# Will this change to a Trainium2 kernel pass its check?

The kernel runs 3 model parts in a row (whispd, granmoe, helium) on the 8 cores of one Trainium2 chip. It is written with Tile and Bass and kept as a source tree under src/, which a build step joins into one file. The check builds it, runs it in the instruction-level simulator with the race detector on, and compares the outputs with a reference. The source before the change passes.

## The change

~~~diff
--- a/src/schedule.py
+++ b/src/schedule.py
@@ -44,12 +44,9 @@
     cross_kv.turned(k, 0, index)
     cross_kv.lifted(k, 0)
     norms.first_gains(k)
+    qkv.seed(k)
+    biases.keys(k)
     norms.turn_in(k)
-    qkv.seed(k)
-    wait(k, k.pe, ("vec.values", 48))
-    for n in (0, 1):
-        biases.emit(k, n)
-        biases.copied(k, n)
     qkv.queries(k, index)
     qkv.keys(k, index)
     cross_kv.product_keys(k, 0, index)
@@ -60,9 +57,10 @@
     self_attn.scores(k)
     cross_kv.keys_copied(k, 0)
     self_attn.maxima(k)
-    consts.below_keys(k, 0, 6)
+    consts.below_keys(k, 0, 3)
     qkv.values(k, index)
     self_attn.rows(k)
+    biases.values(k)
     self_attn.shift(k)
     cross_kv.product_keys(k, 1, index)
     self_attn.mix(k)
@@ -84,11 +82,11 @@
         cross_kv.product_values(k, i, index)
         cross_kv.values_copied(k, i)
         if i == 2:
-            consts.below_keys(k, 6, 9)
+            consts.below_keys(k, 3, 7)
             out_proj.seed_x(k, index)
         if i == 3:
             cross_kv.piece(k, 0)
-            consts.below_keys(k, 9, 12)
+            consts.below_keys(k, 7, 12)
     norms.other_gains(k)
 def cross_attention(k, index):
     t = k.t
@@ -96,18 +94,19 @@
     cross_kv.product_values(k, 5, index)
     cross_q.seed(k)
     wait(k, k.pe, ("kv.vals", 5))
-    warm.spin(k, NORM, bank=3)
+    warm.spin(k, 6, bank=3)
     norms.before_cross(k)
     cross_kv.keys_copied(k, 5)
     cross_kv.values_copied(k, 5)
     cross_kv.piece(k, 1)
     cross_q.emit(k, index)
-    out_proj.seed_bias(k)
-    cross_attn.emit(k)
+    wait(k, k.pe, ("kv.keys", 10))
+    warm.spin(k, 8, bank=5)
+    cross_attn.emit(k, lambda: out_proj.seed_bias(k))
     cross_attn.finish(k)
     out_proj.gather(k, "heads2", t.mix_t2, t.mix_all2, ("cross.mix_t", 1))
     mlp.seed(k)
-    warm.spin(k, 18, bank=3)
+    warm.spin(k, 36, bank=3)
     granmoe_tokens.gain(k)
     fold.expert(k, 0, index)
     consts.emit_folds(k)
--- a/src/whispd/biases.py
+++ b/src/whispd/biases.py
@@ -2,19 +2,25 @@
 from src.common.matmul import row
 from src.common.order import wait
 from src.whispd.config import B_CK, B_CV, B_K, B_V, E
-def emit(k, n):
-    t, bank, ones = k.t, k.ps[(5, 6)[n]], k.t.ones
-    first_k, first_v = ((B_CK, B_CV), (B_K, B_V))[n]
-    for h in range(3):
-        at = E if h == 1 else 0
-        row(k.pe, bank[at : at + E, 192 + h : 193 + h], t.rows[0:1, first_k + h * E : first_k + h * E + E], ones[0:1, 0:1], opens=h < 2)
-    row(k.pe, bank[:, 0:192], ones[0:1, 0:128], t.rows[0:1, first_v : first_v + 192], opens=True).then_inc(k.sem("bias.pe"), 1)
-def copied(k, n):
-    t, bank = k.t, k.ps[(5, 6)[n]]
-    wait(k, k.dve, ("bias.pe", n + 1))
-    k.dve.tensor_copy(out=t.k_bias[0:E, n, 0:3:2], in_=bank[0:E, 192:195:2]).then_inc(k.sem("bias.dve"), 1)
-    k.dve.tensor_copy(out=t.k_bias[E : 2 * E, n, 1:2], in_=bank[E : 2 * E, 193:194]).then_inc(k.sem("bias.dve"), 1)
-    k.dve.tensor_copy(out=t.v_bias[:, n, :], in_=bank[:, 0:192]).then_inc(k.sem("bias.dve"), 1)
+def keys(k):
+    t, dve, bank = k.t, k.dve, k.ps[6]
+    for n, first in enumerate((B_CK, B_K)):
+        for h in range(3):
+            at, column = E if h == 1 else 0, 3 * n + h
+            last = row(k.pe, bank[at : at + E, column : column + 1], t.rows[0:1, first + h * E : first + h * E + E], t.ones[0:1, 0:1], opens=column < 2)
+    last.then_inc(k.sem("bias.pe"), 1)
+    wait(k, dve, ("bias.pe", 1))
+    by_head = bank[:, 0:6].rearrange("e (n h) -> e n h", n=2)
+    for some, heads in ((slice(0, E), slice(0, 3, 2)), (slice(E, 2 * E), slice(1, 2))):
+        dve.tensor_copy(out=t.k_bias[some, :, heads], in_=by_head[some, :, heads]).then_inc(k.sem("bias.dve"), 1)
+def values(k):
+    t, bank = k.t, k.ps[6]
+    wait(k, k.pe, ("vec.values", 48), ("bias.dve", 2))
+    for n, first in enumerate((B_CV, B_V)):
+        last = row(k.pe, bank[:, 192 * n : 192 * n + 192], t.ones[0:1, 0:128], t.rows[0:1, first : first + 192], opens=n == 0)
+    last.then_inc(k.sem("bias.pe"), 1)
+    wait(k, k.dve, ("bias.pe", 2))
+    k.dve.tensor_copy(out=t.v_bias[:].rearrange("p n v -> p (n v)"), in_=bank[:, 0:384]).then_inc(k.sem("bias.dve"), 1)
 def keys_out(k, out, bank, n, width, sem):
     t, dve = k.t, k.dve
     both = bank[0:E, 0 : 2 * width].rearrange("e (h r) -> e h r", h=2)
--- a/src/whispd/cross_attn.py
+++ b/src/whispd/cross_attn.py
@@ -1,5 +1,5 @@
 from concourse import mybir
-from src.common import exchange, softmax
+from src.common import exchange, softmax, warm
 from src.common.kinds import FREE
 from src.common.matmul import chain
 from src.common.order import wait
@@ -53,9 +53,13 @@
         last = chain(k.pe, k.ps[6][0:ROWS, h * WIDE : h * WIDE + WIDE], [(t.probs_c[:, h, i, :], values(t, i)[:, h, :])], opens=h == 0 and i == 0)
     if h == HEADS - 1:
         last.then_inc(k.sem("cross.pv"), 1)
-def emit(k):
+def emit(k, beside):
     for n in range(7):
         scores(k, n)
+        if n == 1:
+            beside()
+        if 1 < n < 6:
+            warm.spin(k, 4, bank=5)
     max_row(k, 0)
     row_copy(k, 0)
     shifted(k, 0, 0)
--- a/src/whispd/cross_kv.py
+++ b/src/whispd/cross_kv.py
@@ -24,7 +24,8 @@
     t, ps, mem_t = k.t, k.ps[5 + i % 2], k.t.mem_t[:, i % 2]
     if i == 0:
         need(k, k.pe, index, "wck.0")
-        wait(k, k.pe, ("bias.dve", 6))
+    if i == 1:
+        wait(k, k.pe, ("bias.dve", 3))
     wait(k, k.pe, ("kv.keys", max(2 * i - 2, 0)), ("kv.mem_t", i + 1))
     for n, (out, cols) in enumerate(pair_and_third(ps, 128)):
         last = chain(k.pe, out, [(t.wck[:, c, cols], mem_t[:, c, :]) for c in range(6)], opens=n == 0)
@@ -36,7 +37,7 @@
     wait(k, k.pe, ("kv.vals", max(i - 1, 0)))
     chain(k.pe, k.ps[VALUES[i]][:, 0:192], [(mem_t[:, c, :], t.wcv[:, c, :]) for c in range(6)], opens=True).then_inc(k.sem("kv.pv"), 1)
 def keys_copied(k, i):
-    wait(k, k.dve, ("kv.pk", i + 1), ("bias.dve", 3))
+    wait(k, k.dve, ("kv.pk", i + 1), ("bias.dve", 2))
     biases.keys_out(k, k.t.keys_c[0:E, i], k.ps[5 + i % 2], 0, 128, k.sem("kv.keys"))
 def values_copied(k, i):
     wait(k, k.act, ("kv.pv", i + 1))
--- a/src/whispd/qkv.py
+++ b/src/whispd/qkv.py
@@ -27,7 +27,7 @@
     k.act.copy(out=t.queries[0:E, 1, :], in_=bank[E : 2 * E, mine]).then_inc(act, 1)
 def keys(k, index):
     _products(k, index, 2, "wk", True)
-    wait(k, k.dve, ("qkv.pe", 2), ("bias.dve", 6))
+    wait(k, k.dve, ("qkv.pe", 2), ("bias.dve", 2))
     biases.keys_out(k, k.t.keys[0:E], k.ps[2], 1, 192, k.sem("qkv.dve"))
 def values(k, index):
     t, pe, bank = k.t, k.pe, k.ps[3]
--- a/src/whispd/self_attn.py
+++ b/src/whispd/self_attn.py
@@ -55,7 +55,7 @@
         for h in range(HEADS):
             last = chain(pe, ps[5][0:ROWS, h * WIDE : h * WIDE + WIDE], [(t.probs[:, j, h * 96 : h * 96 + 96], t.values[:, j, h, :])], opens=j == 0 and h == 0)
     last.then_inc(done, 1)
-    k.dve.wait_ge(done, 6)
+    wait(k, k.dve, ("self.pe", 6), ("bias.dve", 3))
     mixed = ps[5][0:ROWS, 0 : HEADS * WIDE].rearrange("q (h e) -> q h e", h=HEADS)
     softmax.divide(k.dve, t.mixed[:].rearrange("q (h e) -> q h e", h=HEADS), mixed, t.inverse[:], k.sem("self.dve"), 2, t.v_bias[0:ROWS, 1, :])
 def turned(k):
~~~

## Review

Inside src/schedule.py the diff moves the calls for bias rows and qkv.seed and changes or adds warm spins. What is the order of calls around its hunks, and what stands ahead of biases.keys and biases.values?

~~~text
$ cat -n src/schedule.py | sed -n '20,99p'
20	    settle(k)
21	def enter(k, every):
22	    stream.issue(k, every, 0, 1)
23	    vectors.fetch(k, k.sp, "gain", loads.group(k, "gain"))
24	    stream.issue(k, every, 1)
25	    tables.logs(k)
26	    k.locate()
27	    vectors.fetch(k, k.pool, "keys", loads.group(k, "keys"))
28	    consts.emit(k)
29	    vectors.fetch(k, k.pool, "values", loads.group(k, "values"))
30	    exchange.meet(k)
31	    for name in ("cross", "mlp"):
32	        vectors.fetch(k, k.pool, name, loads.group(k, name))
33	    vectors.fetch(k, k.pool, "granmoe", granmoe_loads.vectors(k))
34	    vectors.fetch(k, k.pool, "helium", helium_loads.vectors(k))
35	def whispd(k, index):
36	    self_attention(k, index)
37	    cross_attention(k, index)
38	    feed_forward(k, index)
39	def self_attention(k, index):
40	    t = k.t
41	    wait(k, k.pe, ("consts.pool", 1), ("consts.dve", 2))
42	    norms.statistics(k, index)
43	    norms.normalize(k)
44	    cross_kv.turned(k, 0, index)
45	    cross_kv.lifted(k, 0)
46	    norms.first_gains(k)
47	    norms.turn_in(k)
48	    qkv.seed(k)
49	    wait(k, k.pe, ("vec.values", 48))
50	    for n in (0, 1):
51	        biases.emit(k, n)
52	        biases.copied(k, n)
53	    qkv.queries(k, index)
54	    qkv.keys(k, index)
55	    cross_kv.product_keys(k, 0, index)
56	    cross_kv.product_values(k, 0, index)
57	    cross_kv.values_copied(k, 0)
58	    cross_kv.turned(k, 1, index)
59	    cross_kv.lifted(k, 1)
60	    self_attn.scores(k)
61	    cross_kv.keys_copied(k, 0)
62	    self_attn.maxima(k)
63	    consts.below_keys(k, 0, 6)
64	    qkv.values(k, index)
65	    self_attn.rows(k)
66	    self_attn.shift(k)
67	    cross_kv.product_keys(k, 1, index)
68	    self_attn.mix(k)
69	    cross_kv.turned(k, 2, index)
70	    cross_kv.lifted(k, 2)
71	    cross_kv.product_values(k, 1, index)
72	    cross_kv.values_copied(k, 1)
73	    self_attn.turned(k)
74	    cross_kv.keys_copied(k, 1)
75	    out_proj.gather(k, "heads", t.mix_t, t.mix_all, ("self.dve", 7))
76	    source_tiles(k, index)
77	    out_proj.project(k, "heads", index, "wo", 2, t.mix_all)
78	def source_tiles(k, index):
79	    for i in range(2, 5):
80	        cross_kv.turned(k, i + 1, index)
81	        cross_kv.lifted(k, i + 1)
82	        cross_kv.product_keys(k, i, index)
83	        cross_kv.keys_copied(k, i)
84	        cross_kv.product_values(k, i, index)
85	        cross_kv.values_copied(k, i)
86	        if i == 2:
87	            consts.below_keys(k, 6, 9)
88	            out_proj.seed_x(k, index)
89	        if i == 3:
90	            cross_kv.piece(k, 0)
91	            consts.below_keys(k, 9, 12)
92	    norms.other_gains(k)
93	def cross_attention(k, index):
94	    t = k.t
95	    cross_kv.product_keys(k, 5, index)
96	    cross_kv.product_values(k, 5, index)
97	    cross_q.seed(k)
98	    wait(k, k.pe, ("kv.vals", 5))
99	    warm.spin(k, NORM, bank=3)
~~~

The order is now known: biases.keys lands after norms.first_gains at line 46, and biases.values after self_attn.rows at line 65, before product_keys for tile 1 at line 67. From the cross_kv hunks: which banks, waits and increments do product_keys, keys_copied, product_values and the other functions of src/whispd/cross_kv.py use?

~~~text
$ cat -n src/whispd/cross_kv.py | sed -n '1,75p'
1	from src.common import exchange
2	from src.common.matmul import chain
3	from src.common.order import wait
4	from src.common.stream import need
5	from src.common.transpose import turn
6	from src.whispd import biases
7	from src.whispd.config import E, HEADS, WIDE
8	from src.whispd.qkv import pair_and_third
9	OWN = 6
10	PIECES = ((0, 4), (4, 6))
11	VALUES = (3, 2, 3, 2, 3, 7)
12	def values(t, i):
13	    return t.values_c[:, i, 0 : HEADS * WIDE].rearrange("p (h e) -> p h e", h=HEADS)
14	def turned(k, i, index):
15	    t = k.t
16	    need(k, k.pe, index, f"mem.{(0, 1, 1, 3, 3, 3)[i]}")
17	    wait(k, k.pe, ("kv.mem_t", i))
18	    turn(k.pe, [(k.pb[7][:, c * 128 : c * 128 + 128], t.mem[:, i, c:768:6]) for c in range(6)], t.ident).then_inc(k.sem("kv.turned"), 1)
19	def lifted(k, i):
20	    t = k.t
21	    wait(k, k.act, ("kv.turned", i + 1), ("kv.pv", max(i - 1, 0)))
22	    k.act.copy(out=t.mem_t[:, i % 2], in_=k.pb[7][:, 0:768].rearrange("p (c r) -> p c r", c=6)).then_inc(k.sem("kv.mem_t"), 1)
23	def product_keys(k, i, index):
24	    t, ps, mem_t = k.t, k.ps[5 + i % 2], k.t.mem_t[:, i % 2]
25	    if i == 0:
26	        need(k, k.pe, index, "wck.0")
27	        wait(k, k.pe, ("bias.dve", 6))
28	    wait(k, k.pe, ("kv.keys", max(2 * i - 2, 0)), ("kv.mem_t", i + 1))
29	    for n, (out, cols) in enumerate(pair_and_third(ps, 128)):
30	        last = chain(k.pe, out, [(t.wck[:, c, cols], mem_t[:, c, :]) for c in range(6)], opens=n == 0)
31	    last.then_inc(k.sem("kv.pk"), 1)
32	def product_values(k, i, index):
33	    t, mem_t = k.t, k.t.mem_t[:, i % 2]
34	    if i == 0:
35	        need(k, k.pe, index, "wcv.0")
36	    wait(k, k.pe, ("kv.vals", max(i - 1, 0)))
37	    chain(k.pe, k.ps[VALUES[i]][:, 0:192], [(mem_t[:, c, :], t.wcv[:, c, :]) for c in range(6)], opens=True).then_inc(k.sem("kv.pv"), 1)
38	def keys_copied(k, i):
39	    wait(k, k.dve, ("kv.pk", i + 1), ("bias.dve", 3))
40	    biases.keys_out(k, k.t.keys_c[0:E, i], k.ps[5 + i % 2], 0, 128, k.sem("kv.keys"))
41	def values_copied(k, i):
42	    wait(k, k.act, ("kv.pv", i + 1))
43	    by_head = k.ps[VALUES[i]][:, 0:192].rearrange("r (h e) -> r h e", h=HEADS)
44	    k.act.copy(out=values(k.t, i)[:, :, 0:E], in_=by_head).then_inc(k.sem("kv.vals"), 1)
45	def piece(k, n):
46	    t, (lo, hi) = k.t, PIECES[n]
47	    wait(k, k.pool, ("kv.keys", 2 * hi), ("kv.vals", hi))
48	    flat = lambda ap: ap.rearrange("p i h e -> p (i h e)")
49	    exchange.across_halves(k, f"kv.in{n}", [
50	        (flat(t.keys_c[0:E, OWN + lo : OWN + hi]), flat(t.keys_c[0:E, lo:hi])),
51	        tuple(t.values_c[:, a + lo : a + hi].rearrange("p i w -> p (i w)") for a in (OWN, 0)),
52	    ])
~~~

product_keys for tile i writes bank 5+i%2, and its kv.keys threshold of 2i-2 covers tiles up to i-2, so kv.keys 10 covers tiles 0 to 4 if each adds 2. Open hazards: banks 5 and 6 in self-attention, bias counts, v_bias read times, bank 5 under the warm spins, order cycles. From the hunk in src/whispd/self_attn.py: which banks and waits do scores, rows, shift and mix use around biases.values?

~~~text
$ cat -n src/whispd/self_attn.py | sed -n '1,80p'
1	from src.common import softmax
2	from src.common.kinds import ds
3	from src.common.matmul import chain
4	from src.common.order import wait
5	from src.common.transpose import turn
6	from src.whispd.config import E, HEADS, ROWS, SCALE, WIDE
7	SHIFTED = (4, 2)
8	def scores(k):
9	    t, ps, pe = k.t, k.ps, k.pe
10	    ident = t.ident[0:ROWS, 0:ROWS]
11	    wait(k, pe, ("consts.pool", 3), ("consts.dve", 3), ("qkv.act", 2), ("qkv.dve", 2))
12	    for bank, heads in ((4, (0, 1)), (2, (2,))):
13	        n = len(heads)
14	        wide = t.mask[:, ds(k.at.pe_mask, 192)].rearrange("q (o r) -> q o r", o=1).broadcast_to([ROWS, n, 192])
15	        chain(pe, ps[bank][0:ROWS, 0 : n * 192].rearrange("q (h r) -> q h r", h=n), [(ident, wide)], opens=True)
16	        for i, h in enumerate(heads):
17	            last = chain(pe, ps[bank][0:ROWS, i * 192 : i * 192 + 192], [(t.queries[:, h, :], t.keys[:, h, :])])
18	        last.then_inc(k.sem("self.pe"), 1)
19	def maxima(k):
20	    t, ps = k.t, k.ps
21	    done, dve = k.sem("self.pe"), k.sem("self.dve")
22	    k.dve.wait_ge(done, 1)
23	    softmax.negated_max(k.dve, t.neg[:, 0:2], ps[4][0:ROWS, 0:384].rearrange("q (h r) -> q h r", h=2)).then_inc(dve, 1)
24	    k.dve.wait_ge(done, 2)
25	    softmax.negated_max(k.dve, t.neg[:, 2:3], ps[2][0:ROWS, 0:192]).then_inc(dve, 1)
26	def rows(k):
27	    t, ps, pe = k.t, k.ps, k.pe
28	    done = k.sem("self.pe")
29	    wait(k, pe, ("kv.keys", 2), ("self.dve", 2))
30	    for h in range(HEADS):
31	        last = softmax.max_row(pe, ps[5][E : E + 1, h * 96 : h * 96 + 96], t.neg[:, h : h + 1], t.ident)
32	    last.then_inc(done, 1)
33	    k.act.wait_ge(done, 3)
34	    k.act.copy(out=t.queries[E : E + 1], in_=ps[5][E : E + 1, 0:288].rearrange("e (h q) -> e h q", h=3)).then_inc(k.sem("self.act"), 1)
35	def shift(k):
36	    t, ps, pe = k.t, k.ps, k.pe
37	    done = k.sem("self.pe")
38	    strip = t.mask_t[:].rearrange("r j q -> r (j q)")
39	    for j, bank in enumerate(SHIFTED):
40	        hidden = strip[:, ds(k.at.pe_mask + 96 * j, 96)].rearrange("r (o q) -> r o q", o=1).broadcast_to([ROWS, HEADS, 96])
41	        chain(pe, ps[bank][0:ROWS, 0:288].rearrange("r (h q) -> r h q", h=3), [(t.ident[0:ROWS, 0:ROWS], hidden)], opens=True)
42	    wait(k, pe, ("self.act", 1))
43	    for j, bank in enumerate(SHIFTED):
44	        for h in range(HEADS):
45	            last = chain(pe, ps[bank][0:ROWS, h * 96 : h * 96 + 96], [(t.keys[:, h, j * 96 : j * 96 + 96], t.queries[:, h, :])])
46	        last.then_inc(done, 1)
47	        k.act.wait_ge(done, 4 + j)
48	        softmax.weights(k.act, t.probs[:, j, :], ps[bank][0:ROWS, 0:288], SCALE).then_inc(k.sem("self.act"), 1)
49	def mix(k):
50	    t, ps, pe = k.t, k.ps, k.pe
51	    done = k.sem("self.pe")
52	    wait(k, pe, ("qkv.act", 3))
53	    for j in range(2):
54	        wait(k, pe, ("self.act", 2 + j))
55	        for h in range(HEADS):
56	            last = chain(pe, ps[5][0:ROWS, h * WIDE : h * WIDE + WIDE], [(t.probs[:, j, h * 96 : h * 96 + 96], t.values[:, j, h, :])], opens=j == 0 and h == 0)
57	    last.then_inc(done, 1)
58	    k.dve.wait_ge(done, 6)
59	    mixed = ps[5][0:ROWS, 0 : HEADS * WIDE].rearrange("q (h e) -> q h e", h=HEADS)
60	    softmax.divide(k.dve, t.mixed[:].rearrange("q (h e) -> q h e", h=HEADS), mixed, t.inverse[:], k.sem("self.dve"), 2, t.v_bias[0:ROWS, 1, :])
61	def turned(k):
62	    t, done = k.t, k.sem("self.pe")
63	    wait(k, k.pe, ("self.dve", 6))
64	    turn(k.pe, [(k.pb[4][0:32, j * 96 : j * 96 + 96], t.mixed[:, j:192:6]) for j in range(6)], t.ident).then_inc(done, 1)
65	    k.dve.wait_ge(done, 7)
66	    k.dve.tensor_copy(out=t.mix_t[:], in_=k.pb[4][0:32, 0:576]).then_inc(k.sem("self.dve"), 1)
~~~

The order of cross_kv around product_keys is known, but cross-attention is not yet seen. From the hunk in src/whispd/cross_attn.py: which banks do scores(k, 0) to scores(k, 6) and the later steps use, which kv.keys and other waits stand in them, and what could meet the warm spins in bank 5?

~~~text
$ cat -n src/whispd/cross_attn.py | sed -n '1,80p'
1	from concourse import mybir
2	from src.common import exchange, softmax
3	from src.common.kinds import FREE
4	from src.common.matmul import chain
5	from src.common.order import wait
6	from src.common.transpose import turn
7	from src.whispd.config import E, HEADS, ROWS, SCALE, TILES, WIDE
8	from src.whispd.cross_kv import values
9	ROUNDS = 3
10	ORDER = ((0, 0), (0, 1), (1, 0), (1, 1), (0, 2), (1, 2), (2, 0), (2, 1), (2, 2))
11	RING = 2
12	SHIFTED = (5, 7)
13	def scores(k, n):
14	    t, (h, j) = k.t, ORDER[n]
15	    bank = k.ps[2 + n % RING]
16	    if n < ORDER.index((0, j)) + 1:
17	        wait(k, k.pe, *(((("cq.act", 2), ("kv.keys", 8), ("consts.below", 12)), (("kv.keys", 12),), ())[j]))
18	        if j:
19	            exchange.landed(k, k.pe, f"kv.in{j - 1}", 2 * exchange.EACH)
20	    if n >= RING:
21	        wait(k, k.pe, ("cross.max", n - RING + 1))
22	    chain(k.pe, bank[0:ROWS, :].rearrange("q (i r) -> q i r", i=4), [(t.queries_c[:, h, :], t.keys_c[:, 4 * j : 4 * j + 4, h, :])], opens=True).then_inc(k.sem("cross.s"), 1)
23	    k.dve.wait_ge(k.sem("cross.s"), n + 1)
24	    at = ROUNDS * h + j
25	    softmax.negated_max(k.dve, t.neg9[:, at : at + 1], bank[0:ROWS, :]).then_inc(k.sem("cross.max"), 1)
26	    if j == ROUNDS - 1:
27	        k.dve.wait_ge(k.sem("cross.max"), n + 1)
28	        k.dve.tensor_reduce(out=t.neg[:, h : h + 1], in_=t.neg9[:, 3 * h : 3 * h + 3], axis=FREE, op=mybir.AluOpType.min).then_inc(k.sem("cross.min"), 1)
29	def max_row(k, h):
30	    t = k.t
31	    wait(k, k.pe, ("cross.min", h + 1), ("cross.row", h))
32	    src = k.ps[4][E : E + 1, h * 96 : h * 96 + 96]
33	    softmax.max_row(k.pe, src, t.neg[:, h : h + 1], t.ident).then_inc(k.sem("cross.r"), 1)
34	def row_copy(k, h):
35	    k.act.wait_ge(k.sem("cross.r"), h + 1)
36	    k.act.copy(out=k.t.queries_c[E : E + 1, h, :], in_=k.ps[4][E : E + 1, h * 96 : h * 96 + 96]).then_inc(k.sem("cross.row"), 1)
37	def shifted(k, h, j):
38	    t, u = k.t, ROUNDS * h + j
39	    bank = k.ps[SHIFTED[u % 2]]
40	    wait(k, k.pe, ("cross.exp", u - 1) if u >= 2 else ("kv.vals", 6))
41	    wait(k, k.pe, ("cross.row", h + 1))
42	    for i in range(4):
43	        last = k.pe.matmul(bank[:, i * 96 : i * 96 + 96], lhsT=t.keys_c[:, 4 * j + i, h, :], rhs=t.queries_c[:, h, :], start=i == 0, stop=True, skip_group_check=True)
44	    last.then_inc(k.sem("cross.st"), 1)
45	    k.act.wait_ge(k.sem("cross.st"), u + 1)
46	    out = t.probs_c[:, h, 4 * j : 4 * j + 4, :]
47	    softmax.weights(k.act, out, bank[:, 0:384].rearrange("r (i q) -> r i q", i=4), SCALE).then_inc(k.sem("cross.exp"), 1)
48	def mix(k, h):
49	    t = k.t
50	    for i in range(TILES):
51	        if i % 4 == 0:
52	            wait(k, k.pe, ("cross.exp", ROUNDS * h + i // 4 + 1))
53	        last = chain(k.pe, k.ps[6][0:ROWS, h * WIDE : h * WIDE + WIDE], [(t.probs_c[:, h, i, :], values(t, i)[:, h, :])], opens=h == 0 and i == 0)
54	    if h == HEADS - 1:
55	        last.then_inc(k.sem("cross.pv"), 1)
56	def emit(k):
57	    for n in range(7):
58	        scores(k, n)
59	    max_row(k, 0)
60	    row_copy(k, 0)
61	    shifted(k, 0, 0)
62	    scores(k, 7)
63	    max_row(k, 1)
64	    row_copy(k, 1)
65	    shifted(k, 0, 1)
66	    scores(k, 8)
67	    shifted(k, 0, 2)
68	    shifted(k, 1, 0)
69	    mix(k, 0)
70	    shifted(k, 1, 1)
71	    shifted(k, 1, 2)
72	    max_row(k, 2)
73	    row_copy(k, 2)
74	    mix(k, 1)
75	    for j in range(ROUNDS):
76	        shifted(k, 2, j)
77	    mix(k, 2)
78	def finish(k):
79	    t = k.t
80	    wait(k, k.dve, ("cross.pv", 1))
~~~

self_attn.rows waits kv.keys 2 at line 29, mix writes bank 5 at line 56, and cross_attn scores write banks 2 and 3 while shifted uses banks 5 and 7. From the diff hunk of src/whispd/biases.py: what are the bank accesses of the old emit and of keys_out, who reads k_bias, and which shape do v_bias rows have?

~~~text
$ cat -n src/whispd/biases.py | sed -n '1,40p'
1	from src.common.kinds import ADD
2	from src.common.matmul import row
3	from src.common.order import wait
4	from src.whispd.config import B_CK, B_CV, B_K, B_V, E
5	def emit(k, n):
6	    t, bank, ones = k.t, k.ps[(5, 6)[n]], k.t.ones
7	    first_k, first_v = ((B_CK, B_CV), (B_K, B_V))[n]
8	    for h in range(3):
9	        at = E if h == 1 else 0
10	        row(k.pe, bank[at : at + E, 192 + h : 193 + h], t.rows[0:1, first_k + h * E : first_k + h * E + E], ones[0:1, 0:1], opens=h < 2)
11	    row(k.pe, bank[:, 0:192], ones[0:1, 0:128], t.rows[0:1, first_v : first_v + 192], opens=True).then_inc(k.sem("bias.pe"), 1)
12	def copied(k, n):
13	    t, bank = k.t, k.ps[(5, 6)[n]]
14	    wait(k, k.dve, ("bias.pe", n + 1))
15	    k.dve.tensor_copy(out=t.k_bias[0:E, n, 0:3:2], in_=bank[0:E, 192:195:2]).then_inc(k.sem("bias.dve"), 1)
16	    k.dve.tensor_copy(out=t.k_bias[E : 2 * E, n, 1:2], in_=bank[E : 2 * E, 193:194]).then_inc(k.sem("bias.dve"), 1)
17	    k.dve.tensor_copy(out=t.v_bias[:, n, :], in_=bank[:, 0:192]).then_inc(k.sem("bias.dve"), 1)
18	def keys_out(k, out, bank, n, width, sem):
19	    t, dve = k.t, k.dve
20	    both = bank[0:E, 0 : 2 * width].rearrange("e (h r) -> e h r", h=2)
21	    wide = t.k_bias[0:E, n, 0:3:2].rearrange("e (h o) -> e h o", o=1).broadcast_to([E, 2, width])
22	    dve.tensor_tensor(out=out[:, 0:3:2, :], in0=both, in1=wide, op=ADD).then_inc(sem, 1)
23	    dve.tensor_scalar(out=out[:, 1, :], in0=bank[E : 2 * E, 0:width], scalar1=t.k_bias[E : 2 * E, n, 1:2], scalar2=None, op0=ADD).then_inc(sem, 1)
~~~

The new functions of the diff use bias.pe, bias.dve, vec.values, k_bias, v_bias, t.rows and the B_ offsets, and the diff alone need not show every other user. Which lines of src/ set or read each, which define seed_bias, seed and below_keys, and in which vector group does each bias lie?

~~~text
$ grep -rnE 'bias\.(dve|pe)|[kv]_bias|\bB_C?[KV]\b|vec\.(values|keys)|def (seed_bias|seed|seed_x|below_keys|spin|first_gains|fetch|group|row)\b|"(keys|values)"|consts\.below' src
src/schedule.py:27:    vectors.fetch(k, k.pool, "keys", loads.group(k, "keys"))
src/schedule.py:29:    vectors.fetch(k, k.pool, "values", loads.group(k, "values"))
src/schedule.py:49:    wait(k, k.pe, ("vec.values", 48))
src/schedule.py:63:    consts.below_keys(k, 0, 6)
src/schedule.py:87:            consts.below_keys(k, 6, 9)
src/schedule.py:91:            consts.below_keys(k, 9, 12)
src/common/warm.py:1:def spin(k, count, bank=7):
src/common/consts.py:25:def below_keys(k, lo, hi):
src/common/consts.py:26:    k.dve.memset(k.t.keys_c[64:128, lo:hi], 1.0).then_inc(k.sem("consts.below"), hi - lo)
src/common/vectors.py:1:def fetch(k, engine, group, rows):
src/common/matmul.py:6:def row(pe, out, ones, bias, opens=False):
src/whispd/cross_attn.py:17:        wait(k, k.pe, *(((("cq.act", 2), ("kv.keys", 8), ("consts.below", 12)), (("kv.keys", 12),), ())[j]))
src/whispd/cross_attn.py:82:    softmax.divide(k.dve, t.mixed[:].rearrange("q (h e) -> q h e", h=HEADS), mixed, t.inverse[:], k.sem("cross.div"), 0, t.v_bias[0:ROWS, 0, :])
src/whispd/cross_q.py:7:def seed(k):
src/whispd/cross_kv.py:27:        wait(k, k.pe, ("bias.dve", 6))
src/whispd/cross_kv.py:39:    wait(k, k.dve, ("kv.pk", i + 1), ("bias.dve", 3))
src/whispd/config.py:5:B_Q, B_K, B_V, B_CQ, B_CK, B_CV = (192 * i for i in range(6))
src/whispd/mlp.py:9:def seed(k):
src/whispd/biases.py:4:from src.whispd.config import B_CK, B_CV, B_K, B_V, E
src/whispd/biases.py:7:    first_k, first_v = ((B_CK, B_CV), (B_K, B_V))[n]
src/whispd/biases.py:11:    row(k.pe, bank[:, 0:192], ones[0:1, 0:128], t.rows[0:1, first_v : first_v + 192], opens=True).then_inc(k.sem("bias.pe"), 1)
src/whispd/biases.py:14:    wait(k, k.dve, ("bias.pe", n + 1))
src/whispd/biases.py:15:    k.dve.tensor_copy(out=t.k_bias[0:E, n, 0:3:2], in_=bank[0:E, 192:195:2]).then_inc(k.sem("bias.dve"), 1)
src/whispd/biases.py:16:    k.dve.tensor_copy(out=t.k_bias[E : 2 * E, n, 1:2], in_=bank[E : 2 * E, 193:194]).then_inc(k.sem("bias.dve"), 1)
src/whispd/biases.py:17:    k.dve.tensor_copy(out=t.v_bias[:, n, :], in_=bank[:, 0:192]).then_inc(k.sem("bias.dve"), 1)
src/whispd/biases.py:21:    wide = t.k_bias[0:E, n, 0:3:2].rearrange("e (h o) -> e h o", o=1).broadcast_to([E, 2, width])
src/whispd/biases.py:23:    dve.tensor_scalar(out=out[:, 1, :], in0=bank[E : 2 * E, 0:width], scalar1=t.k_bias[E : 2 * E, n, 1:2], scalar2=None, op0=ADD).then_inc(sem, 1)
src/whispd/plan.py:21:    ("k_bias", [128, 2, 3], F32),
src/whispd/plan.py:22:    ("v_bias", [128, 2, 192], BF16),
src/whispd/plan.py:36:    ("keys", [128, 3, 192], BF16),
src/whispd/plan.py:37:    ("values", [96, 2, 3, 65], BF16),
src/whispd/self_attn.py:60:    softmax.divide(k.dve, t.mixed[:].rearrange("q (h e) -> q h e", h=HEADS), mixed, t.inverse[:], k.sem("self.dve"), 2, t.v_bias[0:ROWS, 1, :])
src/whispd/out_proj.py:8:def seed_x(k, index):
src/whispd/out_proj.py:10:    wait(k, k.pe, ("vec.values", 48))
src/whispd/out_proj.py:16:def seed_bias(k):
src/whispd/loads.py:5:ROWS = {"b_q": c.B_Q, "b_k": c.B_K, "b_v": c.B_V, "b_o": c.B_O, "b_ck": c.B_CK, "b_cv": c.B_CV, "b_cq": c.B_CQ, "b_co": c.B_CO, "b_up": c.B_UP, "b_down": c.B_DOWN}
src/whispd/loads.py:13:    "keys": ("b_q", "b_ck", "b_k"),
src/whispd/loads.py:14:    "values": ("b_cv", "b_v", "b_o"),
src/whispd/loads.py:18:def group(k, name):
src/whispd/qkv.py:9:def seed(k):
(43 lines in all)
~~~

plan.py holds both bias tiles; readers of v_bias are self_attn.py:60 and cross_attn.py:82, and loads.py:13 puts b_q, b_ck and b_k in the group keys. The wait of product_keys(0) on bias.dve 6 is gone. Which lines of src/whispd, src/common and src/schedule.py address banks 0 to 7 or wait on a vec semaphore?

~~~text
$ grep -rnE '(whispd/[a-z_]+|common/[a-z_]+)?.*(\b(ps|pb)\[|bank=[0-9]|vec\.)' src
src/schedule.py:49:    wait(k, k.pe, ("vec.values", 48))
src/schedule.py:99:    warm.spin(k, NORM, bank=3)
src/schedule.py:110:    warm.spin(k, 18, bank=3)
src/schedule.py:117:    warm.spin(k, NORM, bank=3)
src/schedule.py:140:    warm.spin(k, 16, bank=3)
src/schedule.py:143:    warm.spin(k, 16, bank=4)
src/schedule.py:154:    warm.spin(k, 12, bank=7)
src/common/warm.py:1:def spin(k, count, bank=7):
src/common/warm.py:3:        k.pe.matmul(k.ps[bank][:, 0:128], lhsT=k.t.ident[:], rhs=k.t.ident[:], start=True, stop=True, skip_group_check=True)
src/common/vectors.py:3:        engine.dma_start(out=out, in_=src).then_inc(k.sem(f"vec.{group}"), 16)
src/common/prenorm.py:40:            dst = k.pb[bank + part]
src/common/prenorm.py:46:        src = k.pb[bank][:, c * rows : (c + 1) * rows]
src/common/prenorm.py:50:        src = k.pb[bank + 1][:, (c - 3) * rows : (c - 2) * rows]
src/whispd/cross_attn.py:15:    bank = k.ps[2 + n % RING]
src/whispd/cross_attn.py:32:    src = k.ps[4][E : E + 1, h * 96 : h * 96 + 96]
src/whispd/cross_attn.py:36:    k.act.copy(out=k.t.queries_c[E : E + 1, h, :], in_=k.ps[4][E : E + 1, h * 96 : h * 96 + 96]).then_inc(k.sem("cross.row"), 1)
src/whispd/cross_attn.py:39:    bank = k.ps[SHIFTED[u % 2]]
src/whispd/cross_attn.py:53:        last = chain(k.pe, k.ps[6][0:ROWS, h * WIDE : h * WIDE + WIDE], [(t.probs_c[:, h, i, :], values(t, i)[:, h, :])], opens=h == 0 and i == 0)
src/whispd/cross_attn.py:81:    mixed = k.ps[6][0:ROWS, 0 : HEADS * WIDE].rearrange("q (h e) -> q h e", h=HEADS)
src/whispd/cross_attn.py:84:    turn(k.pe, [(k.pb[2][0:32, j * 96 : j * 96 + 96], t.mixed[:, j:192:6]) for j in range(6)], t.ident).then_inc(k.sem("cross.turned"), 1)
src/whispd/cross_attn.py:86:    k.dve.tensor_copy(out=t.mix_t2[:], in_=k.pb[2][0:32, 0:576]).then_inc(k.sem("cross.mix_t"), 1)
src/whispd/cross_q.py:8:    wait(k, k.pe, ("vec.cross", 48), ("self.dve", 7))
src/whispd/cross_q.py:9:    for i, (out, cols) in enumerate(pair_and_third(k.ps[4], 96)):
src/whispd/cross_q.py:12:    t, ps = k.t, k.ps[4]
src/whispd/cross_q.py:21:    k.act.copy(out=t.queries_c[0:E, 0:3:2, :], in_=ps[0:E, 0:192].rearrange("e (h q) -> e h q", h=2)).then_inc(k.sem("cq.act"), 1)
src/whispd/cross_q.py:22:    k.act.copy(out=t.queries_c[0:E, 1, :], in_=ps[E : 2 * E, 0:96]).then_inc(k.sem("cq.act"), 1)
src/whispd/cross_kv.py:18:    turn(k.pe, [(k.pb[7][:, c * 128 : c * 128 + 128], t.mem[:, i, c:768:6]) for c in range(6)], t.ident).then_inc(k.sem("kv.turned"), 1)
src/whispd/cross_kv.py:22:    k.act.copy(out=t.mem_t[:, i % 2], in_=k.pb[7][:, 0:768].rearrange("p (c r) -> p c r", c=6)).then_inc(k.sem("kv.mem_t"), 1)
src/whispd/cross_kv.py:24:    t, ps, mem_t = k.t, k.ps[5 + i % 2], k.t.mem_t[:, i % 2]
src/whispd/cross_kv.py:37:    chain(k.pe, k.ps[VALUES[i]][:, 0:192], [(mem_t[:, c, :], t.wcv[:, c, :]) for c in range(6)], opens=True).then_inc(k.sem("kv.pv"), 1)
src/whispd/cross_kv.py:40:    biases.keys_out(k, k.t.keys_c[0:E, i], k.ps[5 + i % 2], 0, 128, k.sem("kv.keys"))
src/whispd/cross_kv.py:43:    by_head = k.ps[VALUES[i]][:, 0:192].rearrange("r (h e) -> r h e", h=HEADS)
src/whispd/handover.py:23:    warm.spin(k, 14, bank=4)
src/whispd/handover.py:27:        chain(k.pe, k.ps[2 + bank][0:OWN, 0 : hi - lo], [(t.fold24[:], t.slices[:, lo:hi])], opens=True).then_inc(k.sem("hand.pe"), 1)
src/whispd/handover.py:29:    k.act.copy(out=t.own[:, 0:512], in_=k.ps[2][0:OWN, :]).then_inc(k.sem("hand.act"), 1)
src/whispd/handover.py:31:    k.dve.tensor_copy(out=t.own[:, 512:768], in_=k.ps[3][0:OWN, 0:256]).then_inc(k.sem("hand.dve"), 1)
src/whispd/mlp.py:14:        row(k.pe, k.ps[6 + bank][0:ROWS, 0 : hi - lo], t.quarter[0:1, 0:96], t.rows[0:1, B_DOWN + lo : B_DOWN + hi], opens=True)
src/whispd/mlp.py:16:    return k.ps[4 + m // 3][:, m % 3 * 96 : m % 3 * 96 + 96]
src/whispd/mlp.py:31:        k.act.activation(out=t.hid_t[:, 3 * i : 3 * i + 3, :], in_=k.ps[4 + i][:, 0:288].rearrange("f (m q) -> f m q", m=3), func=FN.Gelu_apprx_tanh).then_inc(k.sem("mlp.act"), 1)
src/whispd/mlp.py:35:        k.act.mul(k.t.quarter_x[:, lo:hi], k.ps[bank][0:ROWS, 0 : hi - lo], 0.25).then_inc(k.sem("mlp.quarter"), 1)
(118 lines in all)
~~~

The diff now puts qkv.seed and biases.keys between norms.first_gains and norms.turn_in. src/whispd/qkv.py has seed at line 9: does it wait for the vector group keys, which bank does it open, and which waits do queries, keys and values of that file hold on the PE and DVE?

~~~text
$ cat -n src/whispd/qkv.py | sed -n '1,50p'
1	from src.common.kinds import ds
2	from src.common.matmul import chain, row
3	from src.common.order import wait
4	from src.common.stream import need
5	from src.whispd import biases
6	from src.whispd.config import B_Q, E, ROWS
7	def pair_and_third(bank, n):
8	    return ((bank[:, 0:n], slice(0, 2 * E)), (bank[0:E, n : 2 * n], slice(2 * E, 3 * E)))
9	def seed(k):
10	    wait(k, k.pe, ("vec.keys", 48))
11	    for i, (out, cols) in enumerate(pair_and_third(k.ps[4], 192)):
12	        row(k.pe, out, k.t.rows[0:1, B_Q + cols.start : B_Q + cols.stop], k.t.ones[0:1, 0:192], opens=i == 0)
13	def _products(k, index, bank, name, opens):
14	    t, pe = k.t, k.pe
15	    need(k, pe, index, name + ".0")
16	    for i, (out, cols) in enumerate(pair_and_third(k.ps[bank], 192)):
17	        last = chain(pe, out, [(getattr(t, name)[:, c, cols], t.h_t[:, c, :]) for c in range(6)], opens=opens and i == 0)
18	    last.then_inc(k.sem("qkv.pe"), 1)
19	def queries(k, index):
20	    t, act, bank = k.t, k.sem("qkv.act"), k.ps[4]
21	    wait(k, k.pe, ("ln_a.lo", 3), ("ln_a.hi", 3))
22	    _products(k, index, 4, "wq", False)
23	    k.act.wait_ge(k.sem("qkv.pe"), 1)
24	    mine = ds(k.at.act_rows, 96)
25	    both = bank[0:E, 0:384].rearrange("e (h q) -> e h q", h=2)
26	    k.act.copy(out=t.queries[0:E, 0:3:2, :], in_=both[:, :, mine]).then_inc(act, 1)
27	    k.act.copy(out=t.queries[0:E, 1, :], in_=bank[E : 2 * E, mine]).then_inc(act, 1)
28	def keys(k, index):
29	    _products(k, index, 2, "wk", True)
30	    wait(k, k.dve, ("qkv.pe", 2), ("bias.dve", 6))
31	    biases.keys_out(k, k.t.keys[0:E], k.ps[2], 1, 192, k.sem("qkv.dve"))
32	def values(k, index):
33	    t, pe, bank = k.t, k.pe, k.ps[3]
34	    need(k, pe, index, "wv.0")
35	    wait(k, pe, ("kv.vals", 1))
36	    for j in range(2):
37	        last = chain(pe, bank[0:ROWS, j * 192 : j * 192 + 192], [(t.h_t[:, c, j * 96 : j * 96 + 96], t.wv[:, c, :]) for c in range(6)], opens=j == 0)
38	    last.then_inc(k.sem("qkv.pe"), 1)
39	    k.act.wait_ge(k.sem("qkv.pe"), 3)
40	    k.act.copy(out=t.values[:, :, :, 0:E], in_=bank[0:ROWS, 0:384].rearrange("r (j h e) -> r j h e", j=2, h=3)).then_inc(k.sem("qkv.act"), 1)
~~~

qkv.seed waits vec.keys 48, then opens bank 4; that wait precedes biases.keys on the PE. It now stands before norms.turn_in. prenorm.py:40-50 takes its bank as an argument. Which banks do the gain and turn functions of norms.py take, with which waits and increments?

~~~text
$ grep -rnE . src/whispd/norms.py
1:from src.common import prenorm
2:from src.common.order import wait
3:from src.common.stream import need
4:from src.whispd import config as c
5:from src.whispd.out_proj import residual
6:def _of(k, first):
7:    return k.t.gains[:, first : first + 6]
8:def _tiles(k):
9:    return [[(k.t.x[:, i, lo : lo + 384], lo, []) for lo in (0, 384)] for i in range(2)]
10:def statistics(k, index):
11:    need(k, k.dve, index, "x")
12:    prenorm.statistics(k, "ln_a", _tiles(k))
13:def normalize(k):
14:    prenorm.normalize(k, "ln_a", _tiles(k))
15:def first_gains(k):
16:    t = k.t
17:    k.dve.wait_ge(k.sem("vec.gain"), 32)
18:    k.dve.tensor_copy(out=t.gains[:, 0:12], in_=t.gains_in[:, 0:12]).then_inc(k.sem("gains.dve"), 1)
19:def turn_in(k):
20:    t = k.t
21:    k.dve.wait_ge(k.sem("gains.dve"), 1)
22:    k.act.wait_ge(k.sem("gains.dve"), 1)
23:    ready = [[("ln_a.dve", 8 + 2 * i), ("consts.pool", 1)] for i in range(2)]
24:    prenorm.transposed(k, "ln_a", 2, _of(k, c.GAIN_A), _of(k, c.BIAS_A), 2, t.h_t, ready)
25:def other_gains(k):
26:    wait(k, k.dve, ("vec.cross", 48), ("vec.mlp", 80))
27:    k.dve.tensor_copy(out=k.t.gains[:, 12:36], in_=k.t.gains_in[:, 12:36]).then_inc(k.sem("gains.dve"), 1)
28:    k.dve.wait_ge(k.sem("gains.dve"), 2)
29:    k.act.wait_ge(k.sem("gains.dve"), 2)
30:def before_cross(k):
31:    prenorm.residual(k, "ln_c", residual(k, "heads"), _of(k, c.GAIN_C), _of(k, c.BIAS_C), 2, k.t.h_t[:, :, 0:96])
32:def before_mlp(k):
33:    prenorm.residual(k, "ln_m", residual(k, "heads2"), _of(k, c.GAIN_M), _of(k, c.BIAS_M), 2, k.t.h_t[:, :, 0:96])
~~~

The lines seen of prenorm.py:40-50 name their banks only through the variable bank. What are the waits, banks and increments in src/common/prenorm.py?

~~~text
$ grep -rnE 'prenorm|^def (column|gains|turn|lift|statistics|wait|row|chain|spin|below_keys)|bank|opens|start=|wait_ge|wait\(|then_inc\(k?\.?sem' src/common
src/common/transpose.py:1:def turn(pe, blocks, ident):
src/common/warm.py:1:def spin(k, count, bank=7):
src/common/warm.py:3:        k.pe.matmul(k.ps[bank][:, 0:128], lhsT=k.t.ident[:], rhs=k.t.ident[:], start=True, stop=True, skip_group_check=True)
src/common/arena.py:26:def banks(psum):
src/common/arena.py:34:        nc.psum_tensor("banks", [128, 8 * 512], F32),
src/common/stream.py:8:    engine.wait_ge(slot(k, i), 16 * (i // RING + 1))
src/common/stream.py:12:            k.sp.wait_ge(k.sem(name), count)
src/common/order.py:1:def wait(k, engine, *conditions):
src/common/order.py:3:        engine.wait_ge(k.sem(name), count)
src/common/consts.py:19:    wait(k, pool, ("consts.dve", 1))
src/common/consts.py:22:        wait(k, pool, ("consts.pool", step))
src/common/consts.py:24:        pool.affine_select(out=out, in_=out, compare_op=op, fill=fill, base=0, pattern=[[-sign, n]], channel_multiplier=sign).then_inc(k.sem("consts.pool"), 1)
src/common/consts.py:25:def below_keys(k, lo, hi):
src/common/consts.py:26:    k.dve.memset(k.t.keys_c[64:128, lo:hi], 1.0).then_inc(k.sem("consts.below"), hi - lo)
src/common/vectors.py:3:        engine.dma_start(out=out, in_=src).then_inc(k.sem(f"vec.{group}"), 16)
src/common/matmul.py:1:def chain(pe, out, pairs, opens=False):
src/common/matmul.py:4:        last = pe.matmul(out, lhsT=lhs_t, rhs=rhs, start=opens and i == 0, stop=i == len(pairs) - 1, skip_group_check=True)
src/common/matmul.py:6:def row(pe, out, ones, bias, opens=False):
src/common/matmul.py:7:    return chain(pe, out, [(ones, bias)], opens)
src/common/exchange.py:31:    engine.wait_ge(k.sem(name), count)
src/common/exchange.py:34:        engine.wait_ge(k.sem(name + ".left"), count)
src/common/exchange.py:47:            k.pool.wait_ge(k.sem("blank"), i)
src/common/exchange.py:48:            k.pool.memset(tensor[:], 0.0).then_inc(k.sem("blank"), 1)
src/common/exchange.py:49:            k.pool.wait_ge(k.sem("blank"), i + 1)
src/common/context.py:9:        self.ps, self.pb = arena.banks(psum)
src/common/softmax.py:6:    return pe.matmul(out, lhsT=negated, rhs=ident[0:rows, 0:rows], start=True, stop=True, skip_group_check=True)
src/common/softmax.py:12:    dve.reciprocal(out=inverse, in_=mixed[:, :, e]).then_inc(sem, 1)
src/common/softmax.py:13:    dve.wait_ge(sem, at + 1)
src/common/softmax.py:15:        dve.scalar_tensor_tensor(out=out[:, h, :], in0=mixed[:, h, 0:e], scalar=inverse[:, h : h + 1], in1=bias[:, e * h : e * h + e], op0=MUL, op1=ADD).then_inc(sem, 1)
src/common/prenorm.py:5:def statistics(k, name, tiles):
src/common/prenorm.py:9:            wait(k, k.dve, *waits)
src/common/prenorm.py:11:        k.dve.wait_ge(d, 3 * i + 2)
src/common/prenorm.py:16:    wait(k, k.act, (name + ".dve", 3 * i + 3))
src/common/prenorm.py:18:    k.act.wait_ge(a, 2 * i + 1)
src/common/prenorm.py:23:        k.dve.wait_ge(k.sem(name + ".act"), 2 * i + 2)
src/common/prenorm.py:27:def normalize_banks(k, name, tile):
src/common/prenorm.py:30:    k.dve.wait_ge(k.sem(name + ".act"), 2)
src/common/prenorm.py:33:    wait(k, k.act, (name + ".dve", 4))
src/common/prenorm.py:34:    k.act.activation(out=t.xn[:, 0, first:768], in_=two, func=FN.Identity, scale=t.ln_rstd[:, 0:1], bias=t.ln_shift[:, 0:1]).then_inc(k.sem(name + ".act"), 1)
src/common/prenorm.py:35:def transposed(k, name, m, gain, bias, bank, out, ready_at):
(53 lines in all)
~~~

turn_in takes prenorm bank 2 and, by prenorm.py:50, bank 3; seed sits in bank 4, the key rows in bank 6. Still open: the moved out_proj.seed_bias, now after scores(1) in the PE order. Which banks does it open, and which waits guard it?

~~~text
$ cat -n src/whispd/out_proj.py | sed -n '1,60p'
1	from src.common import exchange
2	from src.common.kinds import ds
3	from src.common.matmul import chain, row
4	from src.common.order import wait
5	from src.common.stream import need
6	from src.whispd.config import B_CO, B_O, ROWS
7	HALVES = ((0, 0, 512), (1, 512, 768))
8	def seed_x(k, index):
9	    need(k, k.pe, index, "x")
10	    wait(k, k.pe, ("vec.values", 48))
11	    x = k.t.x[:].rearrange("q p d -> q (p d)")
12	    for bank, lo, hi in HALVES:
13	        out = k.ps[bank][0:ROWS, 0 : hi - lo]
14	        chain(k.pe, out, [(k.t.ident[0:ROWS, 0:ROWS], x[:, ds(k.at.pe_half + lo, hi - lo)])], opens=True)
15	        row(k.pe, out, k.t.ones[0:1, 0:96], k.t.rows[0:1, B_O + lo : B_O + hi])
16	def seed_bias(k):
17	    wait(k, k.pe, ("vec.mlp", 80), ("ln_c.dve", 5), ("ln_c.act", 3))
18	    for bank, lo, hi in HALVES:
19	        row(k.pe, k.ps[bank][0:ROWS, 0 : hi - lo], k.t.ones[0:1, 0:96], k.t.rows[0:1, B_CO + lo : B_CO + hi])
20	def gather(k, name, src, out, after):
21	    wait(k, k.pool, after)
22	    exchange.within_half(k, name, lambda g, member: (out[32 * g : 32 * g + 32].rearrange("p j q -> p (j q)"), src[:]))
23	def project(k, name, index, weights, pieces, mixed):
24	    w = getattr(k.t, weights)
25	    for i in range(max(pieces - 3, 0), pieces):
26	        need(k, k.pe, index, f"{weights}.{i}")
27	    exchange.landed(k, k.pe, name, exchange.WITHIN)
28	    for bank, lo, hi in HALVES:
29	        chain(k.pe, k.ps[bank][0:ROWS, 0 : hi - lo], [(mixed[:, j, :], w[:, j, lo:hi]) for j in range(6)]).then_inc(k.sem(name + ".pe"), 1)
30	def residual(k, name):
31	    return [(k.ps[bank][0:ROWS, 0 : hi - lo], lo, [(name + ".pe", bank + 1)]) for bank, lo, hi in HALVES]
~~~

seed_bias adds rows to banks 0 and 1, keeping its waits on ln_c.dve 5 and ln_c.act 3. An earlier grep was cut at 40 of 43 lines, and stream.py:12 waits on semaphores named elsewhere. Over the whole of src/, where else do bias.dve, bias.pe, kv.keys, NORM or the callers of cross_attn.emit and seed_bias appear, and what is each threshold?

~~~text
$ grep -rnE 'bias\.(dve|pe)"|"kv\.keys"|\bNORM\b|seed_bias|cross_attn\.emit|biases\.(emit|copied)|for _ in range\(count|out=t\.ones|memset\(.*ones' src
src/schedule.py:11:NORM = 18
src/schedule.py:51:        biases.emit(k, n)
src/schedule.py:52:        biases.copied(k, n)
src/schedule.py:99:    warm.spin(k, NORM, bank=3)
src/schedule.py:105:    out_proj.seed_bias(k)
src/schedule.py:106:    cross_attn.emit(k)
src/schedule.py:117:    warm.spin(k, NORM, bank=3)
src/common/warm.py:2:    for _ in range(count):
src/common/consts.py:11:    dve.memset(t.ones_col[:], 1.0)
src/common/consts.py:13:    dve.memset(t.ones[:], 1.0).then_inc(d, 1)
src/whispd/cross_attn.py:17:        wait(k, k.pe, *(((("cq.act", 2), ("kv.keys", 8), ("consts.below", 12)), (("kv.keys", 12),), ())[j]))
src/whispd/cross_kv.py:27:        wait(k, k.pe, ("bias.dve", 6))
src/whispd/cross_kv.py:28:    wait(k, k.pe, ("kv.keys", max(2 * i - 2, 0)), ("kv.mem_t", i + 1))
src/whispd/cross_kv.py:39:    wait(k, k.dve, ("kv.pk", i + 1), ("bias.dve", 3))
src/whispd/cross_kv.py:40:    biases.keys_out(k, k.t.keys_c[0:E, i], k.ps[5 + i % 2], 0, 128, k.sem("kv.keys"))
src/whispd/cross_kv.py:47:    wait(k, k.pool, ("kv.keys", 2 * hi), ("kv.vals", hi))
src/whispd/biases.py:11:    row(k.pe, bank[:, 0:192], ones[0:1, 0:128], t.rows[0:1, first_v : first_v + 192], opens=True).then_inc(k.sem("bias.pe"), 1)
src/whispd/biases.py:14:    wait(k, k.dve, ("bias.pe", n + 1))
src/whispd/biases.py:15:    k.dve.tensor_copy(out=t.k_bias[0:E, n, 0:3:2], in_=bank[0:E, 192:195:2]).then_inc(k.sem("bias.dve"), 1)
src/whispd/biases.py:16:    k.dve.tensor_copy(out=t.k_bias[E : 2 * E, n, 1:2], in_=bank[E : 2 * E, 193:194]).then_inc(k.sem("bias.dve"), 1)
src/whispd/biases.py:17:    k.dve.tensor_copy(out=t.v_bias[:, n, :], in_=bank[:, 0:192]).then_inc(k.sem("bias.dve"), 1)
src/whispd/self_attn.py:29:    wait(k, pe, ("kv.keys", 2), ("self.dve", 2))
src/whispd/out_proj.py:16:def seed_bias(k):
src/whispd/qkv.py:30:    wait(k, k.dve, ("qkv.pe", 2), ("bias.dve", 6))
~~~

By the grep, no bias.dve, bias.pe or kv.keys user lies outside the lines read, NORM is 18, and emit and seed_bias each had one caller, which the diff rewrites. Neither prenorm nor the SBUF placement was read in full, so whether they hold anything further is open. Does the new order keep every bank and bias guarded?

## Verdict

1. The change splits bias rows: keys in bank 6 before turn_in, values in bank 6 after self_attn.rows; it moves seed_bias and adds warm spins in bank 5.
2. Key rows: qkv.seed waits vec.keys 48 (qkv.py:10), and loads.py:13 puts b_ck and b_k in that group. Columns 0 and 1 open the two partition halves. k_bias readers wait bias.dve 2.
3. Bank 6: values waits bias.dve 2 before overwriting; product_keys(1) waits bias.dve 3. Product 0 uses bank 5, which the old bias rows used and the new ones leave, so its dropped wait is not needed.
4. Seed in bank 4 meets turn_in in banks 2 and 3 (norms.py:24, prenorm.py:50): disjoint.
5. v_bias: mix waits bias.dve 3 before its read; cross_attn.py:82 comes later on the DVE.
6. Spins: bank 5 was last read by keys_copied(4), covered by kv.keys 10 (two per tile, cross_kv.py:40); shifted(0, 0) reopens it after them on the PE. Emission puts keys_copied(4) earlier, so no cycle.
7. seed_bias keeps its waits, and banks 0 and 1 are not those of scores 0 and 1.
8. consts.below adds 3+4+5=12, the threshold at cross_attn.py:17.
9. The weightiest risk is bank 6 reuse; waits close it. SBUF placement of the bias tiles was not opened and stays open, with small weight.

Forecast: passes.

## The check

~~~text
tile_stack_whispd_granmoe_helium.py: 46 modules, 1617 lines
Relative error of output 0 in the simulator: 4.685e-03
Relative error of output 1 in the simulator: 5.064e-03
Relative error of output 2 in the simulator: 6.052e-03
1 passed
~~~

## What the pass rests on

The changed kernel passed, with relative errors of 4.685e-03 to 6.052e-03, which agrees with the answer but shows no cause. Bank 6 reuse was named as the weightiest risk. Does removing the PE wait on bias.dve 3 in product_keys for tile 1 leave the DVE read of the value rows in bank 6 unordered?

In src/whispd/cross_kv.py the wait on bias.dve 3 for tile 1 keeps product_keys from opening bank 6 on the PE before the DVE copy in biases.values has read columns 0 to 383 of that bank into v_bias. The PE waits between them name self.act 1, kv.keys 0 and kv.mem_t 2, and none of them needs that copy: ACT raises self.act and kv.mem_t, and kv.keys 0 needs no increment. Without the wait, the DVE read and the PE write of bank 6 have no order, so the race detector should stop the run.

~~~diff
--- a/src/whispd/cross_kv.py
+++ b/src/whispd/cross_kv.py
@@ -24,8 +24,6 @@
     t, ps, mem_t = k.t, k.ps[5 + i % 2], k.t.mem_t[:, i % 2]
     if i == 0:
         need(k, k.pe, index, "wck.0")
-    if i == 1:
-        wait(k, k.pe, ("bias.dve", 3))
     wait(k, k.pe, ("kv.keys", max(2 * i - 2, 0)), ("kv.mem_t", i + 1))
     for n, (out, cols) in enumerate(pair_and_third(ps, 128)):
         last = chain(k.pe, out, [(t.wck[:, c, cols], mem_t[:, c, :]) for c in range(6)], opens=n == 0)
~~~

The build should succeed and the run should likely end in a PSUM bank conflict: PsumBankConflict on PSUM bank 6 between the PE matmul of product_keys for tile 1 and the DVE tensor_copy into v_bias in biases.values.

~~~text
tile_stack_whispd_granmoe_helium.py: 46 modules, 1615 lines
E   concourse.bass_interp.WorkerRaceCondition: Worker process crashed during simulation: 1 (exit code 1), 2 (exit code 1), 3 (exit code 1), 4 (exit code 1), 5 (exit code 1), 6 (exit code 1), 7 (exit code 1), 8 (exit code 1)
E   Worker 1 raised bass_rust.PsumBankConflict: PSUM bank conflict (core 0): DVE READ(banks) and the earlier PE WRITE(banks) both use PSUM bank 6, partitions 0-31, and nothing orders them: the earlier instruction is PE instruction #108 and engine DVE is only synchronized with PE instructions through #96. Two engines may not access one 2048-byte PSUM bank within the same 32-partition quadrant at the same time, reads included and whether or not their bytes overlap (here partitions 0-127 on PE and 0-127 on DVE): the bank is one single-ported RAM per partition and the hardware does not arbitrate. On trn2 the NEFF runs to completion and NRT reports TRAINIUM_NC_ERROR_TYPE_PSUM_COLLISION (NRT_EXEC_COMPLETED_WITH_ERR, code 1004), a colliding read can return corrupted data and a colliding Activation or DVE write is mostly dropped; measured for every pairing of a PE write, an Activation read or write and a DVE read or write in one block, clean across quadrants and across banks. Order the two with a semaphore wait, or put them on different banks. (neuron-cc's scheduler fences such pairs, in a p
E   Prior Instruction I-668 :  PE Matmult out=[dt.float32@banks_set+3072:[[4096, 128], [1, 128]]] in=[dt.bfloat16@timed_kernel/mem_t_140_set+1152:[[1536, 128], [1, 128]], dt.bfloat16@timed_kernel/wck_108_set+576:[[1152, 128], [1, 128]]] start_tensor_calc=False stop_tensor_calc=False tile_size=(128, 128) tile_position=(0, 0)  layer=timed_kernel
E   Current Instruction I-649 : DVE TensorCopy wait:S[bias.pe]>=2 out=[dt.bfloat16@timed_kernel/v_bias_119_set:[[384, 128], [1, 384]]] in=[dt.float32@banks_set+3072:[[4096, 128], [1, 384]]]  update:S[bias.dve]++1 layer=timed_kernel
E   Prior WRITE AP: PhysicalAccessPattern(ap=[[4096, 128], [1, 128]], offset=3072, dtype=dt.float32, dynamic_ap_info=None, memref='banks', memsetref='banks_set', shape_register=None, bass_ap=None)
E   Current READ AP: PhysicalAccessPattern(ap=[[4096, 128], [1, 384]], offset=3072, dtype=dt.float32, dynamic_ap_info=None, memref='banks', memsetref='banks_set', shape_register=None, bass_ap=None)
E   Prior Instruction Traceback:
E     File "test_sim_stack_whispd_granmoe_helium.py", line 1161, in test_tile_stack_whispd_granmoe_helium
E       _rtest()
E     File "test_sim_stack_whispd_granmoe_helium.py", line 867, in test_tile_stack_whispd_granmoe_helium
E       _ret = tile_stack_whispd_granmoe_helium_kernel(tc, ins, outs)
E     File "src/main.py:19, in tile_stack_whispd_granmoe_helium_kernel
E       schedule__emit(k)
E     File "src/schedule.py:17, in schedule__emit
E       schedule__whispd(k, index)
E     File "src/schedule.py:36, in schedule__whispd
E       schedule__self_attention(k, index)
E     File "src/schedule.py:65, in schedule__self_attention
E       whispd_cross_kv__product_keys(k, 1, index)
E     File "src/whispd/cross_kv.py:29, in whispd_cross_kv__product_keys
E       last = common_matmul__chain(k.pe, out, [(t.wck[:, c, cols], mem_t[:, c, :]) for c in range(6)], opens=n == 0)
E     File "src/common/matmul.py:4, in common_matmul__chain
E       last = pe.matmul(out, lhsT=lhs_t, rhs=rhs, start=opens and i == 0, stop=i == len(pairs) - 1, skip_group_check=True)
E   Current Instruction Traceback:
E     File "test_sim_stack_whispd_granmoe_helium.py", line 1161, in test_tile_stack_whispd_granmoe_helium
E       _rtest()
E     File "test_sim_stack_whispd_granmoe_helium.py", line 867, in test_tile_stack_whispd_granmoe_helium
E       _ret = tile_stack_whispd_granmoe_helium_kernel(tc, ins, outs)
E     File "src/main.py:19, in tile_stack_whispd_granmoe_helium_kernel
E       schedule__emit(k)
E     File "src/schedule.py:17, in schedule__emit
E       schedule__whispd(k, index)
E     File "src/schedule.py:36, in schedule__whispd
E       schedule__self_attention(k, index)
E     File "src/schedule.py:63, in schedule__self_attention
E       whispd_biases__values(k)
E     File "src/whispd/biases.py:23, in whispd_biases__values
E       k.dve.tensor_copy(out=t.v_bias[:].rearrange("p n v -> p (n v)"), in_=bank[:, 0:384]).then_inc(k.sem("bias.dve"), 1)
E   (The other workers' errors are in this exception's `raised`, and on stderr.)
1 failed
~~~

## Why

In the changed kernel, biases.values puts the value rows in PSUM bank 6, and the DVE copies them into v_bias, which raises bias.dve to 3. product_keys for tile 1 in src/whispd/cross_kv.py writes the same bank after a PE wait on bias.dve 3. With only that wait removed, worker 1 raised PsumBankConflict: nothing ordered the bank 6 matmul of product_keys and the DVE copy into v_bias. This bears out that wait; the runs do not isolate the other waits, the moved seed_bias or the warm spins.

In the source before the change and in the version that passed, a PE wait on bias.dve stood between the bias rows in bank 6 and the key products of tile 1 that reuse it; the run without that wait failed.

Read before the verdict: src/schedule.py:20-99, src/whispd/cross_kv.py:1-75, src/whispd/self_attn.py:1-80, src/whispd/cross_attn.py:1-80, src/whispd/biases.py:1-40, src/whispd/qkv.py:1-50, src/whispd/out_proj.py:1-60.
